# Will this change to a Trainium2 kernel pass its check?

The kernel runs 3 model parts in a row (ditxl, bertb, codegen350) on the 8 cores of one Trainium2 chip. It is written with Tile and Bass and kept as a source tree under src/, which a build step joins into one file. The check builds it, runs it in the instruction-level simulator with the race detector on, and compares the outputs with a reference. The source before the change passes.

## The change

~~~diff
--- a/src/bertb/qkv.py
+++ b/src/bertb/qkv.py
@@ -14,11 +14,12 @@
     k.dve.tensor_copy(t.b_cols[:], ps).then_inc(s.bc_dve, 1)
 def fixed(k):
     t, s, dve = k.t, k.s, k.dve
+    dve.memset(t.d_hid[64:, 4, :], 0.0).then_inc(s.bf_dve, 1)
     dve.wait_ge(s.op1_act, 6)
     for v in (t.b_qT0, t.b_qT1, t.b_kT0, t.b_kT1):
         dve.memset(v[64:128, :], 0.0).then_inc(s.bf_dve, 1)
     dve.memset(t.b_vA[:, :, :, c.E : c.E + 1], 1.0).then_inc(s.bf_dve, 1)
-    dve.wait_ge(s.bf_dve, 4)
+    dve.wait_ge(s.bf_dve, 5)
     for v in (t.b_kT0, t.b_kT1):
         dve.memset(v[c.AUG : c.AUG + 1, :], 1.0).then_inc(s.bf_dve, 1)
 def hand_over(k, p):
@@ -43,9 +44,9 @@
     into = lambda out: out.rearrange("p (i s b) -> p i s b", s=8, i=c.NT)
     ps = [k.bank(b)[:, : c.T] for b in BANKS]
     act.wait_ge(s.bc_dve, 1)
-    act.wait_ge(s.bf_dve, 7)
+    act.wait_ge(s.bf_dve, 8)
     dve.wait_ge(s.bc_dve, 1)
-    dve.wait_ge(s.bf_dve, 7)
+    dve.wait_ge(s.bf_dve, 8)
     act.wait_ge(s.bq_pe, 1)
     dve.wait_ge(s.bq_pe, 2)
     for h in range(2):
--- a/src/codegen350/ff.py
+++ b/src/codegen350/ff.py
@@ -19,19 +19,15 @@
     k.act.wait_ge(s.cf_pe, 1)
     for m in range(4):
         k.act.activation(t.c_hid[:, m, :], ps[:, m, :], ACT.Gelu_apprx_tanh, bias=t.b_cols[:, 62 + m : 63 + m]).then_inc(s.cf_act, 1)
-def share_start(k):
-    t, s, pe = k.t, k.s, k.pe
-    pe.wait_ge(s.cl_dve, 13)
-    for a in range(2):
-        o, at = k.bank(SHARE[a])[: c.B, :], slice(512 * a, 512 * a + 512)
-        pe.matmul(o, t.c_fr[:], t.c_bdn[:, at], start=True, stop=False, skip_group_check=True)
-        for i in range(4):
-            pe.matmul(o[:, 128 * i : 128 * i + 128], t.c_xm[:, (4 * a + i) % c.XC, :], t.ident[:], start=False, stop=False, skip_group_check=True)
+def own(k):
+    t = k.t
+    for arm in k.dve.switch_core_id(n=128):
+        k.dve.tensor_copy(t.c_xo[:], t.c_x[:, arm.logical % 8 % c.XC, :]).then_inc(k.s.cl_dve, 1)
 def share_down(k, a):
     o, at = k.bank(SHARE[a])[: c.B, :], slice(512 * a, 512 * a + 512)
     k.pe.wait_ge(k.s.cf_act, 4)
     for m in range(4):
-        k.pe.matmul(o, k.t.c_hid[:, m, :], k.t.c_wdn[:, m, at], start=False, stop=False, skip_group_check=True)
+        k.pe.matmul(o, k.t.c_hid[:, m, :], k.t.c_wdn[:, m, at], start=m == 0, stop=False, skip_group_check=True)
 def share(k):
     t, s, pe, act, dve = k.t, k.s, k.pe, k.act, k.dve
     pe.wait_ge(s.cs_dve, 10)
@@ -52,9 +48,12 @@
 def finish(k):
     t, s, pe, dve, pool = k.t, k.s, k.pe, k.dve, k.pool
     ps = k.bank(SUM)[: c.B, :128]
+    pe.wait_ge(s.cl_dve, 13)
+    pe.matmul(ps, t.c_xo[:], t.ident[:], start=True, stop=False)
+    pe.matmul(ps, t.ones[0:1, : c.B], t.c_bdn[:], start=False, stop=False)
     pe.wait_ge(s.x_part, exchange.RECV)
     for r in range(8):
-        last = pe.matmul(ps, t.ident[: c.B, : c.B], t.c_pr[:, r, :], start=r == 0, stop=r == 7)
+        last = pe.matmul(ps, t.ident[: c.B, : c.B], t.c_pr[:, r, :], start=False, stop=r == 7)
     last.then_inc(s.cf_pe, 1)
     dve.wait_ge(s.cf_pe, 4)
     dve.tensor_copy(t.c_blk[:], ps).then_inc(s.cf_dve, 1)
--- a/src/codegen350/plan.py
+++ b/src/codegen350/plan.py
@@ -9,7 +9,7 @@
         at,
         ("c_rot", [128, 128], BF, f, z), ("c_rot4", [128, 4, 128], BF, f, z), ("c_swap", [128, 64, 2], BF, f, z), ("c_row", [1, 2, 128], F32, f, z), ("c_cs", [1, 2, 16], BF, f, z),
         ("c_one", [1, 1], F32, f, z), ("c_csc", [128, 2], F32, f, z), ("c_hrow", [1, 2, 128], BF, f, z),
-        ("c_first", [128, 1], F32, f, z), ("c_fr", [1, B], BF, f, z), ("c_bdn", [1, D], BF, f, z),
+        ("c_bdn", [1, 128], BF, f, z),
     )
 def key(at, i, first):
     return run(at, (f"c_k{i}", CACHE, BF, first, "cattn"))
@@ -35,7 +35,7 @@
         ("c_z", [64, 2, B], BF, "cqkv", "cattn"), ("c_sb", [128, 2, B], BF, "cattn", "cattn"), ("c_nm", [B, 2], F32, "cattn", "cattn"),
         ("c_nmax", [B, 2], BF, "cattn", "cattn"), ("c_mrow", [1, 2, B], BF, "cattn", "cattn"), ("c_p", [128, 4, B], BF, f, "cattn"),
         ("c_ps", [128, 2, B], F32, "cattn", "cattn"), ("c_dd", [128, 2, B], F32, "cattn", "cattn"), ("c_u", [64, 2, B], F32, "cattn", "cattn"), ("c_mix", [128, 2, B], BF, "cattn", "cout"),
-        ("c_hid", [128, 4, B], BF, "cattn", "cout"), ("c_xm", x, BF, "cqkv", "cout"), ("c_part", [B, D], BF, "cout", "cout"),
+        ("c_hid", [128, 4, B], BF, "cattn", "cout"), ("c_xo", h, BF, "cqkv", "cout"), ("c_part", [B, D], BF, "cout", "cout"),
         ("c_pr", [B, 8, 128], BF, "cqkv", "cout"), ("c_blk", [B, 128], BF, "cout", "cout"), ("c_y", [B, 8, 128], BF, "cqkv", "cout"),
     )
 
--- a/src/codegen350/qkv.py
+++ b/src/codegen350/qkv.py
@@ -23,9 +23,6 @@
     t, m = k.t, ln(k)
     variance(k, m, 1), scaled(k, m, 1)
     affine(k, m, 1, t.c_hT[:], t.b_cols[:, 46:54], t.b_cols[:, 54:62], [j % c.XC for j in range(c.KC)])
-def own(k):
-    t = k.t
-    k.dve.tensor_scalar(t.c_xm[:], t.c_x[:], t.c_first[:], None, ALU.mult).then_inc(k.s.cl_dve, 1)
 def products(k):
     t, s, pe, dve, act = k.t, k.s, k.pe, k.dve, k.act
     for i, n in enumerate("qkv"):
--- a/src/codegen350/rot.py
+++ b/src/codegen350/rot.py
@@ -1,10 +1,4 @@
 from src.common.kernel import ALU
-def ranks(k):
-    t, s, dve = k.t, k.s, k.dve
-    for arm in dve.switch_core_id(n=128):
-        one = 1.0 if arm.logical % 8 == 0 else 0.0
-        dve.memset(t.c_first[:], one).then_inc(s.cr_dve, 1)
-        dve.memset(t.c_fr[:], one).then_inc(s.cr_dve, 1)
 def masks(k):
     t, s, dve = k.t, k.s, k.dve
     for out, value in (
@@ -15,7 +9,7 @@
 def rows(k):
     t, s, dve = k.t, k.s, k.dve
     dve.wait_ge(s.rows_c, 48)
-    dve.wait_ge(s.cr_dve, 10)
+    dve.wait_ge(s.cr_dve, 8)
     for h in range(2):
         for odd in range(2):
             at = slice(64 * h + odd, 64 * h + 32, 2)
@@ -23,7 +17,7 @@
             dve.tensor_scalar(t.c_row[:, 1, at], t.c_cs[:, 1, :], -1.0 if odd else 1.0, None, ALU.mult).then_inc(s.cr_dve, 1)
 def rotation(k, bank):
     t, s, dve, pe = k.t, k.s, k.dve, k.pe
-    pe.wait_ge(s.cr_dve, 18)
+    pe.wait_ge(s.cr_dve, 16)
     ps = k.bank(bank)[:, 0:2]
     for i in range(2):
         last = pe.matmul(ps[:, i : i + 1], t.c_row[:, i, :], t.c_one[:], start=True, stop=True)
@@ -33,16 +27,16 @@
     dve.tensor_copy(t.c_csc[:], ps).then_inc(s.cr_dve, 1)
     dve.tensor_copy(t.c_swap[:, :, 0], pairs[:, :, 1]).then_inc(s.cr_dve, 1)
     dve.tensor_copy(t.c_swap[:, :, 1], pairs[:, :, 0]).then_inc(s.cr_dve, 1)
-    dve.wait_ge(s.cr_dve, 21)
+    dve.wait_ge(s.cr_dve, 19)
     dve.tensor_scalar(t.c_swap[:], t.c_swap[:], t.c_csc[:, 1:2], None, ALU.mult).then_inc(s.cr_dve, 1)
-    dve.wait_ge(s.cr_dve, 22)
+    dve.wait_ge(s.cr_dve, 20)
     swapped = t.c_swap[:].rearrange("p a two -> p (a two)")
     dve.scalar_tensor_tensor(t.c_rot[:], t.ident[:], t.c_csc[:, 0:1], swapped, ALU.mult, ALU.add).then_inc(s.cr_dve, 1)
-    dve.wait_ge(s.cr_dve, 23)
+    dve.wait_ge(s.cr_dve, 21)
     for i in range(4):
         h, r = i // 2, i % 2
         dve.tensor_copy(t.c_rot4[:, i, 64 * r : 64 * r + 64], t.c_rot[:, 64 * h : 64 * h + 64]).then_inc(s.cr_dve, 1)
 def zeros(k):
     k.dve.memset(k.t.c_p[:], 0.0).then_inc(k.s.cr_dve, 1)
-COLUMNS, ROT = 19, 27
+COLUMNS, ROT = 17, 25
 
--- a/src/common/exchange.py
+++ b/src/common/exchange.py
@@ -2,7 +2,7 @@
 RECV = 16
 SENT = 16
 TO0 = 4
-LAST = {"sent": 3, "sent_m1": 1, "sent_mix": 2, "sent_h2": 3, "sent_h2b": 3, "sent_hand": 2, "sent_bmix": 1, "sent_hc": 1, "sent_ff": 6, "sent_x1": 1, "sent_pair": 1}
+LAST = {"sent": 2, "sent_m1": 1, "sent_m2": 1, "sent_mix": 2, "sent_h2": 3, "sent_h2b": 3, "sent_hand": 2, "sent_bmix": 1, "sent_hc": 1, "sent_ff": 6, "sent_x1": 1, "sent_pair": 1}
 def all_sent(k, engine):
     for name, n in LAST.items():
         engine.wait_ge(getattr(k.s, name), n * SENT)
--- a/src/common/sems.py
+++ b/src/common/sems.py
@@ -1,6 +1,6 @@
 from src.common.stream import NAMES as STREAM
 COMMON = (
-    "su_pool su_fix enda got0 got1 end end2 late_q late_u late_f late_v sent sent_m1 sent_mix sent_h2 sent_h2b sent_hand sent_bmix sent_hc sent_ff sent_x1 sent_pair sent0 own0 sent1 "
+    "su_pool su_fix enda got0 got1 end end2 late_q late_u late_f late_v sent sent_m1 sent_m2 sent_mix sent_h2 sent_h2b sent_hand sent_bmix sent_hc sent_ff sent_x1 sent_pair sent0 own0 sent1 "
     "own1 sent2 own2 at_pe at_max at_row at_exp at_pv at_mix"
 ).split()
 DITXL = (
--- a/src/ditxl/down.py
+++ b/src/ditxl/down.py
@@ -2,6 +2,7 @@
 from src.common.kernel import ALU
 from src.common.stream import landed
 from src.ditxl import config as c
+from src.ditxl.qkv import FIXED
 BANKS = ((0, 4, 5), (2, 3, 1))
 SUM_BANKS = ((6, 7, 6), (3, 6, 7))
 def down(k, u, first, last_chunk):
@@ -10,16 +11,18 @@
         if u == 0:
             landed(k, pe, "d_wdn")
             pe.wait_ge(s.op1_act, 6)
+            pe.wait_ge(s.bf_dve, 1)
+            pe.wait_ge(s.su_fix, FIXED)
         else:
             dve.wait_ge(s.sent_ff, 3 * exchange.SENT)
     for m in range(first, last_chunk):
         if m >= 3:
             pe.wait_ge(s.dn_dve, 9 * u + m - 2)
         ps = k.bank(BANKS[u][m % 3])[:, :384]
-        for j, n in enumerate(c.CHUNKS):
+        for j in range(5):
             if m == 0:
                 pe.wait_ge(s.up_act, 5 * u + j + 1)
-            mm = pe.matmul(ps, t.d_wdn[:n, j, 128 * m : 128 * m + 128], t.d_hid[:n, j, :], start=j == 0, stop=j == 4)
+            mm = pe.matmul(ps, t.d_wdn[:, j, 128 * m : 128 * m + 128], t.d_hid[:, j, :], start=j == 0, stop=j == 4)
         mm.then_inc(s.dn_pe, 1)
         dve.wait_ge(s.dn_pe, 9 * u + m + 1)
         dve.tensor_copy(t.d_part[:, :, m, :], ps.rearrange("p (s l) -> p s l", s=8)).then_inc(s.dn_dve, 1)
--- a/src/ditxl/heads.py
+++ b/src/ditxl/heads.py
@@ -30,5 +30,6 @@
     pe.wait_ge(s.qv_act, 2)
     attn.second_half(
         k, a, {("T0", 0): lambda: mod.second_sums(k, bank), ("T0", 1): lambda: mod.second_rest(k, bank),
-               ("T0", 3): lambda: (columns.second_biases(k), mod.second_rows(k, bank)), ("row1",): lambda: pe.wait_ge(s.md_dve, 9)})
+               ("T0", 3): lambda: (columns.second_biases(k), mod.second_rows(k, bank)), ("row1",): lambda: pe.wait_ge(s.md_dve, 9),
+               **{("T1", 2 + i): lambda i=i: mod.second_sum(k, a.o_banks[0], i) for i in range(4)}})
 
--- a/src/ditxl/mod.py
+++ b/src/ditxl/mod.py
@@ -42,13 +42,15 @@
     dve.wait_ge(s.md_pe, pe_at + 2)
     dve.tensor_copy(out[:], ps[:n, :128]).then_inc(s.md_dve, 1)
     k.pool.wait_ge(s.md_dve, dve_at + 2)
-def total(k, bank, n, every, sem, dve_at):
+def total(k, bank, n, every, sem, dve_at, senders=range(8)):
     t, s, pe = k.t, k.s, k.pe
-    pe.wait_ge(sem, exchange.RECV)
-    pe.wait_ge(s.md_dve, dve_at + 2)
-    for r in range(8):
+    if senders[0] == 0:
+        pe.wait_ge(sem, exchange.RECV)
+        pe.wait_ge(s.md_dve, dve_at + 2)
+    for r in senders:
         last = pe.matmul(k.bank(bank)[:, :n], every[:, r, :], t.ident_f[:n, :n], start=r == 0, stop=r == 7)
-    last.then_inc(s.md_pe, 1)
+    if senders[-1] == 7:
+        last.then_inc(s.md_pe, 1)
 def first(k, bank):
     t, ps = k.t, k.bank(bank)
     sums(k, ps, t.d_wm1, range(c.M1), "d_wm1")
@@ -83,11 +85,13 @@
 def second_rows(k, bank):
     t = k.t
     rows(k, k.bank(bank), c.M2, t.d_m2, t.d_m2r, 4, 7)
-    exchange.gather(k, t.d_m2a[:], t.d_m2r[:], k.s.x_m2, "R b f -> S b R f")
-def second_total(k, bank):
+    exchange.gather(k, t.d_m2a[:], t.d_m2r[:], k.s.x_m2, "R b f -> S b R f", k.s.sent_m2)
+def second_sum(k, bank, i):
+    if i == 0:
+        k.pe.wait_ge(k.s.at_mix, 2)
+    total(k, bank, c.M2, k.t.d_m2a, k.s.x_m2, 7, range(2 * i, 2 * i + 2))
+def second_values(k, bank):
     t, s, dve = k.t, k.s, k.dve
-    k.pe.wait_ge(s.at_mix, 2)
-    total(k, bank, c.M2, t.d_m2a, s.x_m2, 7)
     b = t.d_cols
     dve.wait_ge(s.md_pe, 7)
     dve.wait_ge(s.co_dve, 3)
--- a/src/ditxl/qkv.py
+++ b/src/ditxl/qkv.py
@@ -7,12 +7,12 @@
 def fixed(k):
     t, s, pool = k.t, k.s, k.pool
     todo = [(t.d_vA[:, :, :, c.E : c.E + 1], 1.0)] + [(v[64:128, :], 0.0) for v in (t.d_qT0, t.d_kT0, t.d_qT1, t.d_kT1)]
-    todo += [(v[c.AUG : c.AUG + 1, :], 1.0) for v in (t.d_kT0, t.d_kT1)]
+    todo += [(v[c.AUG : c.AUG + 1, :], 1.0) for v in (t.d_kT0, t.d_kT1)] + [(t.d_wdn[64:, 4, :], 0.0)]
     pool.wait_ge(s.su_pool, 9)
     for i, (out, value) in enumerate(todo):
         pool.wait_ge(s.su_fix, i)
         pool.memset(out, value).then_inc(s.su_fix, 1)
-FIXED = 7
+FIXED = 8
 def tokens(k):
     t, s, pe = k.t, k.s, k.pe
     pe.wait_ge(s.w_q, 16)
--- a/src/main.py
+++ b/src/main.py
@@ -17,6 +17,7 @@
         spec[layer + "_b_up"] = (ALL,)
         spec[layer + "_w_down"] = (ALL, None)
     spec["bertb_w_up"], spec["bertb_b_up"], spec["bertb_w_down"] = (None, "hbm"), ("hbm",), ("hbm", None)
+    spec["codegen350_b_down"] = (ALL,)
     spec["codegen350_w_o"] = (ALL, None)
     spec["codegen350_k_past"] = (None, ALL, None, None)
     spec["codegen350_v_past"] = (None, ALL, None, None)
--- a/src/plan.py
+++ b/src/plan.py
@@ -46,8 +46,8 @@
 LOADED = {"late_f": {"c_wdn", "c_wo"}, "late_v": {"c_v0", "c_v1", "c_v2", "c_v3"}}
 LATE = LOADED["late_f"] | LOADED["late_v"]
 NEW = {"c_nmax", "c_mrow", "c_ps", "c_dd", "c_u", "c_mix", "c_part"}
-SUM = {"c_pr", "c_blk", "c_y", "ident"}
-FIRST = {n for n, *_ in PLAN} - LATE - NEW - SUM | {"ident"}
-SECOND = NEW | LATE | {"c_sb", "c_nm", "c_p", "c_xm", "c_z", "c_v", "c_hid", "c_hrow", "c_fr", "c_bdn", "c_pr", "ones", "ident"}
+SUM = {"c_pr", "c_blk", "c_y", "c_xo", "c_bdn", "ones", "ident"}
+FIRST = {n for n, *_ in PLAN} - LATE - NEW - SUM | {"ident", "ones", "c_xo", "c_bdn"}
+SECOND = NEW | LATE | {"c_sb", "c_nm", "c_p", "c_z", "c_v", "c_hid", "c_hrow", "c_pr", "ones", "ident"}
 SECOND |= {"d_wdn", "d_hid", "d_part", "d_pr1", "d_mod", "d_r", "d_y", "d_out"}
 
--- a/src/schedule.py
+++ b/src/schedule.py
@@ -35,7 +35,7 @@
     heads.run(k)
     oproj.send_mix(k)
     own.own_rows(k, 6)
-    mod.second_total(k, 4)
+    mod.second_values(k, 4)
     own.residual(k, 6)
     oproj.turn(k, 0), oproj.project(k, 0)
     bqkv.columns(k, 7)
@@ -46,6 +46,7 @@
     oproj.project(k, 1, 1)
     k.pe.wait_ge(k.s.op0_act, 5)
     keys.turns(k, 0, (6, 7, 3))
+    warm(k, 4, 5)
     up.up(k, 0, 0, 2)
     oproj.ln2_start(k, 1)
     keys.turned(k, k.pe, 3)
@@ -57,12 +58,10 @@
     down.residual(k, 0)
     down.down(k, 0, 0, 3), down.send(k, 0, 0)
     down.down(k, 0, 3, 6), down.send(k, 0, 1)
-    down.down(k, 0, 6, 7)
+    down.down(k, 0, 6, 9)
     down.total(k, 0, 0), bqkv.hand_over(k, 0)
-    down.down(k, 0, 7, 8)
-    down.total(k, 0, 1), bqkv.hand_over(k, 1)
-    down.down(k, 0, 8, 9), down.send(k, 0, 2)
-    rot.ranks(k), rot.masks(k), rot.rows(k)
+    down.total(k, 0, 1), bqkv.hand_over(k, 1), down.send(k, 0, 2)
+    rot.masks(k), rot.rows(k)
     up.late(k, 0, 1), up.gelu(k, 1, 0, 1)
     k.act.preload_act_table_set("natural_log_exp_and_others")
     rot.rotation(k, 3)
@@ -105,7 +104,6 @@
     down.send(k, 1, 0), down.send(k, 1, 1)
     down.down(k, 1, 6, 7)
     keys.turned(k, k.pe, 8)
-    down.residual(k, 1)
 def codegen350(k):
     cqkv.ln_start(k)
     down.down(k, 1, 7, 8)
@@ -119,7 +117,7 @@
     k.pe.wait_ge(k.s.ro_act, 2)
     cqkv.products(k)
     keys.back(k, 9, 5), keys.back(k, 11, 1)
-    cqkv.own(k)
+    cff.own(k), down.residual(k, 1)
     k.act.preload_act_table(ACT.Gelu_apprx_tanh)
     k.pe.wait_ge(k.s.dn_dve, 17)
     cff.up(k, 0, 2)
@@ -133,7 +131,6 @@
     down.down(k, 1, 8, 9), down.send(k, 1, 2)
     scores.row(k)
     scores.exps(k)
-    cff.share_start(k)
     k.pe.wait_ge(k.s.dn_dve, 18)
     scores.values(k)
     cff.share_down(k, 0), cff.share_down(k, 1)
--- a/src/stream_order.py
+++ b/src/stream_order.py
@@ -7,6 +7,7 @@
     d.first(k)
     d.second(k)
     b.first(k)
+    wait(s.sent_m2, SENT)
     g.keys(k, 2), g.keys(k, 3)
     wait(s.sent_mix, 2 * SENT)
     b.up(k, 0), b.up(k, 1)
@@ -17,14 +18,13 @@
     g.keys(k, 1)
     wait(s.bo_pe, 3)
     g.qkv(k)
+    wait(s.sent_x1, SENT)
     g.values(k, 2)
-    wait(s.sent_x1, SENT)
+    wait(s.sent_pair, SENT)
     g.values(k, 1)
-    wait(s.sent_pair, SENT)
-    g.values(k, 3)
     wait(s.sent_hc, SENT)
     g.ff(k, 0)
-    g.values(k, 0)
+    g.values(k, 3), g.values(k, 0)
     g.ff(k, 1), g.out(k)
     wait(s.late_v, 64)
 
~~~

## Review

The schedule fixes the program order of every engine. The question here is which calls stand around the places in the first 80 lines of src/schedule.py where the diff moves, adds or replaces calls, among them second_values, warm and down.

~~~text
$ cat -n src/schedule.py | sed -n '1,80p'
1	from concourse import mybir
2	from src.bertb import ff, qkv as bqkv
3	from src.bertb import heads as bheads
4	from src.bertb import load as bload
5	from src.bertb import oproj as boproj
6	from src.bertb import out as bout
7	from src.codegen350 import ff as cff
8	from src.codegen350 import keys, rot, scores
9	from src.codegen350 import qkv as cqkv
10	from src import stream_order as stream
11	from src.codegen350 import load as gload
12	from src.codegen350.load import COUNTS
13	from src.plan import FIRST, LOADED, SECOND, SUM
14	from src.common import exchange, setup
15	from src.common.warm import warm
16	from src.ditxl import columns, down, heads, ln1, load, mod, oproj, out, own, qkv, up
17	BF, ACT = mybir.dt.bfloat16, mybir.ActivationFunctionType
18	def first_vectors(k):
19	    mod.silu(k)
20	    load.short_rows(k)
21	    columns.first_biases(k, 6)
22	    mod.first(k, 7)
23	    load.late_rows(k), load.rows(k), bload.rows(k), gload.rows(k)
24	def start(k):
25	    k.act.preload_act_table_set("exp_and_others")
26	    setup.constants(k)
27	    load.early(k)
28	    qkv.fixed(k)
29	    mod.cond(k, 7)
30	    k.act.preload_act_table_set("natural_log_exp_and_others")
31	    ln1.ln1(k, lambda: first_vectors(k), lambda: mod.first_total(k, 7))
32	    mod.first_columns(k, 7)
33	    mod.apply_first(k)
34	def ditxl(k):
35	    heads.run(k)
36	    oproj.send_mix(k)
37	    own.own_rows(k, 6)
38	    mod.second_total(k, 4)
39	    own.residual(k, 6)
40	    oproj.turn(k, 0), oproj.project(k, 0)
41	    bqkv.columns(k, 7)
42	    oproj.turn(k, 1)
43	    oproj.ln2_start(k, 0)
44	    oproj.project(k, 1, 0, 1)
45	    oproj.ln2_end(k, 0), oproj.send_h2(k, 0)
46	    oproj.project(k, 1, 1)
47	    k.pe.wait_ge(k.s.op0_act, 5)
48	    keys.turns(k, 0, (6, 7, 3))
49	    up.up(k, 0, 0, 2)
50	    oproj.ln2_start(k, 1)
51	    keys.turned(k, k.pe, 3)
52	    up.up(k, 0, 2)
53	    oproj.ln2_end(k, 1), oproj.send_h2(k, 1)
54	    k.act.preload_act_table(ACT.Gelu_apprx_tanh)
55	    up.up(k, 1), up.up(k, 2)
56	    bqkv.fixed(k)
57	    down.residual(k, 0)
58	    down.down(k, 0, 0, 3), down.send(k, 0, 0)
59	    down.down(k, 0, 3, 6), down.send(k, 0, 1)
60	    down.down(k, 0, 6, 7)
61	    down.total(k, 0, 0), bqkv.hand_over(k, 0)
62	    down.down(k, 0, 7, 8)
63	    down.total(k, 0, 1), bqkv.hand_over(k, 1)
64	    down.down(k, 0, 8, 9), down.send(k, 0, 2)
65	    rot.ranks(k), rot.masks(k), rot.rows(k)
66	    up.late(k, 0, 1), up.gelu(k, 1, 0, 1)
67	    k.act.preload_act_table_set("natural_log_exp_and_others")
68	    rot.rotation(k, 3)
69	def bertb(k):
70	    bqkv.products(k), bqkv.empty(k)
71	    k.pe.wait_ge(k.s.cr_dve, rot.COLUMNS)
72	    late = lambda m, bank, *span: lambda: up.late(k, m, bank, *span)
73	    bheads.run(k, lambda: (down.total(k, 0, 2), boproj.residual(k)), {
74	        ("q",): late(1, 2, 0, 3), ("v",): late(1, 2, 3, 6), ("T0", 0): late(1, 2, 6), ("T0", 1): late(2, 3, 0, 2), ("T0", 2): late(2, 3, 2, 4), ("row",): late(2, 3, 4, 7), ("T1", 0): late(2, 3, 7),
75	    })
76	    boproj.send_mix(k, 8)
77	    k.pe.wait_ge(k.s.at_mix, 8)
78	    k.pe.wait_ge(k.s.up_act, 6)
79	    keys.turns(k, 3, (6, 7, 1))
80	    boproj.project(k)
~~~

The diff shows down waiting on bf_dve 1 and su_fix. The question is how src/ditxl/down.py orders its engines.

~~~text
$ cat -n src/ditxl/down.py | sed -n '1,52p'
1	from src.common import exchange
2	from src.common.kernel import ALU
3	from src.common.stream import landed
4	from src.ditxl import config as c
5	BANKS = ((0, 4, 5), (2, 3, 1))
6	SUM_BANKS = ((6, 7, 6), (3, 6, 7))
7	def down(k, u, first, last_chunk):
8	    t, s, pe, dve = k.t, k.s, k.pe, k.dve
9	    if first == 0:
10	        if u == 0:
11	            landed(k, pe, "d_wdn")
12	            pe.wait_ge(s.op1_act, 6)
13	        else:
14	            dve.wait_ge(s.sent_ff, 3 * exchange.SENT)
15	    for m in range(first, last_chunk):
16	        if m >= 3:
17	            pe.wait_ge(s.dn_dve, 9 * u + m - 2)
18	        ps = k.bank(BANKS[u][m % 3])[:, :384]
19	        for j, n in enumerate(c.CHUNKS):
20	            if m == 0:
21	                pe.wait_ge(s.up_act, 5 * u + j + 1)
22	            mm = pe.matmul(ps, t.d_wdn[:n, j, 128 * m : 128 * m + 128], t.d_hid[:n, j, :], start=j == 0, stop=j == 4)
23	        mm.then_inc(s.dn_pe, 1)
24	        dve.wait_ge(s.dn_pe, 9 * u + m + 1)
25	        dve.tensor_copy(t.d_part[:, :, m, :], ps.rearrange("p (s l) -> p s l", s=8)).then_inc(s.dn_dve, 1)
26	def send(k, u, p):
27	    t, s, f = k.t, k.s, slice(3 * p, 3 * p + 3)
28	    k.pool.wait_ge(s.dn_dve, 9 * u + 3 * p + 3)
29	    exchange.scatter(k, (t.d_pr0, t.d_pr1)[u][:, :, f, :], t.d_part[:, :, f, :], getattr(s, f"x_ff_{u}{p}"), "R p S m l -> S p R m l", s.sent_ff)
30	def residual(k, u):
31	    t, dve = k.t, k.dve
32	    dve.tensor_tensor(t.d_r[:, u], t.d_r[:, u], t.d_mbd[:].unsqueeze(2).to_broadcast([128, c.KC, c.L]), ALU.add).then_inc(k.s.rd_dve, 1)
33	def total(k, u, p):
34	    t, s, pe, dve = k.t, k.s, k.pe, k.dve
35	    ps = k.bank(SUM_BANKS[u][p])[:, : 3 * c.L]
36	    f = slice(3 * p, 3 * p + 3)
37	    pe.wait_ge(getattr(s, f"x_ff_{u}{p}"), exchange.RECV)
38	    if u == 0:
39	        pe.wait_ge(s.up_act, 5)
40	    else:
41	        pe.wait_ge(s.dn_dve, 18)
42	    if p == 2 and u == 0:
43	        pe.wait_ge(s.rd_dve, 4)
44	    for r in range(8):
45	        mm = pe.matmul(ps, t.ident[:], (t.d_pr0, t.d_pr1)[u][:, r, f, :], start=r == 0, stop=r == 7)
46	    mm.then_inc(s.rd_pe, 1)
47	    dve.wait_ge(s.rd_pe, 3 * u + p + 1)
48	    if p == 0:
49	        dve.wait_ge(s.rd_dve, 10 * u + 1)
50	    for m in range(3):
51	        j = 3 * p + m
52	        dve.scalar_tensor_tensor(t.d_y[:, u, j, :], ps[:, c.L * m : c.L * m + c.L], t.d_mod[:, 3, j : j + 1], t.d_r[:, u, j, :], ALU.mult, ALU.add).then_inc(s.rd_dve, 1)
~~~

Open hazards: the d_hid memset without its op1_act wait, warm on bank 4, and bank 4 in second_sum. The diff splits second_total into second_sum inside the attention callbacks and second_values. The question is at which point src/common/attn.py runs the callbacks ("T1", 2 + i), and how the second half ends, with the increments of at_mix and the readers of the o banks.

~~~text
$ cat -n src/common/attn.py | sed -n '81,128p'
81	def pv(k, a, h, i):
82	    s, pe, n = k.s, k.pe, a.n
83	    pe.wait_ge(s.at_exp, a.b["exp"] + h * n + i + 1)
84	    w = a.e + 1
85	    o = k.bank(a.o_banks[h])
86	    for j in range(n):
87	        last = pe.matmul(o[:, w * j : w * j + w], a.pT[:, h, i, 128 * j : 128 * j + 128], a.vA[:, i, h, :w], start=i == 0 and j == 0, stop=i == n - 1, skip_group_check=True)
88	    if i == n - 1:
89	        last.then_inc(s.at_pv, 1)
90	def finish(k, a, h):
91	    s, dve, n, w = k.s, k.dve, a.n, a.e + 1
92	    o = k.bank(a.o_banks[h])[:, : n * w].rearrange("p (j w) -> p j w", w=w)
93	    dve.wait_ge(s.at_pv, a.b["pv"] + h + 1)
94	    if h == 1:
95	        dve.wait_ge(s.at_mix, a.b["mix"] + 2)
96	    dve.reciprocal(a.rec[:], o[:, :, a.e : a.e + 1]).then_inc(s.at_mix, 1)
97	    dve.wait_ge(s.at_mix, a.b["mix"] + 2 * h + 1)
98	    dve.tensor_mul(a.mix[:, :, a.e * h : a.e * h + a.e], o[:, :, : a.e], a.rec[:].to_broadcast([128, n, a.e])).then_inc(s.at_mix, 1)
99	def second_half(k, a, hooks):
100	    n = a.n
101	    at = lambda *p: p in hooks and hooks[p]()
102	    row(k, a, 0, 1)
103	    empty_row(k, a, 0, 1, k.act)
104	    for i in range(n):
105	        s_tile(k, a, 1, i)
106	        maximum(k, a, 1, i)
107	        t_tile(k, a, 0, i)
108	        exp(k, a, 0, i)
109	        at("T0", i)
110	        if i:
111	            pv(k, a, 0, i - 1)
112	    at("row1")
113	    row(k, a, 1, 0)
114	    empty_row(k, a, 1, 0, k.dve)
115	    pv(k, a, 0, n - 1)
116	    row(k, a, 1, 1)
117	    empty_row(k, a, 1, 1, k.dve)
118	    at("row")
119	    for i in range(n):
120	        t_tile(k, a, 1, i)
121	        exp(k, a, 1, i)
122	        at("T1", i)
123	        if i:
124	            pv(k, a, 1, i - 1)
125	        else:
126	            finish(k, a, 0)
127	    pv(k, a, 1, n - 1)
128	    finish(k, a, 1)
~~~

The callbacks in the diff use a.o_banks[0], while second_values keeps bank 4 from the schedule. The question is which banks src/ditxl/heads.py assigns.

~~~text
$ cat -n src/ditxl/heads.py | sed -n '1,33p'
1	from src.common import attn
2	from src.ditxl import config as c
3	from src.ditxl import columns, mod, qkv
4	def heads(k):
5	    t = k.t
6	    zero = dict(pe=0, max=0, row=0, exp=0, pv=0, mix=0)
7	    return attn.Heads(c.NT, c.E, c.AUG, c.SCALE, (0, 2, 6), (4, 5), (t.d_qT0, t.d_qT1), (t.d_kT0, t.d_kT1), t.d_vA, t.d_pT, t.d_nmax, t.d_rec, t.d_mix, zero)
8	def run(k):
9	    a, s, pe = heads(k), k.s, k.pe
10	    tile = lambda i: (attn.s_tile(k, a, 0, i), attn.maximum(k, a, 0, i))
11	    bank = a.o_banks[1]
12	    qkv.tokens(k)
13	    columns.columns(k, 4)
14	    qkv.turn(k, 0)
15	    qkv.empty_turn(k, k.act, 0, 0), qkv.empty_turn(k, k.dve, 1, 0)
16	    qkv.turn(k, 1)
17	    qkv.empty_turn(k, k.act, 0, 1), qkv.empty_turn(k, k.act, 1, 1)
18	    pe.wait_ge(s.qt_dve, 1)
19	    tile(0)
20	    pe.wait_ge(s.qt_act, 2)
21	    tile(1)
22	    pe.wait_ge(s.qt_act, 3)
23	    tile(2)
24	    pe.wait_ge(s.co_dve, 1)
25	    qkv.v(k, 0)
26	    tile(3), tile(4), tile(5)
27	    qkv.v(k, 1)
28	    attn.row(k, a, 0, 0)
29	    attn.empty_row(k, a, 0, 0, k.act)
30	    pe.wait_ge(s.qv_act, 2)
31	    attn.second_half(
32	        k, a, {("T0", 0): lambda: mod.second_sums(k, bank), ("T0", 1): lambda: mod.second_rest(k, bank),
33	               ("T0", 3): lambda: (columns.second_biases(k), mod.second_rows(k, bank)), ("row1",): lambda: pe.wait_ge(s.md_dve, 9)})
~~~

attn.py line 98 raises at_mix to 2 on DVE at T1 step 0, and heads.py line 7 gives o_banks (4, 5), so bank 4 in second_values matches. The question is what warm does on bank 4 and with which arguments.

~~~text
$ cat -n src/common/warm.py | sed -n '1,4p'
1	def warm(k, bank, n):
2	    rhs = k.t.ident[:].unsqueeze(1).to_broadcast([128, 4, 128])
3	    for _ in range(n):
4	        k.pe.matmul(k.bank(bank), k.t.ident[:], rhs, start=True, stop=True)
~~~

The new warm on bank 4 stands after oproj.project and keys.turns. The question is which banks src/ditxl/oproj.py uses.

~~~text
$ cat -n src/ditxl/oproj.py | sed -n '1,64p'
1	from src.common import exchange
2	from src.common.kernel import ALU, BF
3	from src.common.norm_t import Norm, affine, center, copies, mean_pe, scaled, variance
4	from src.common.stream import landed
5	from src.ditxl import config as c
6	TURN = (0, 4)
7	GROUP = ((1, 2, 3), (5, 0, 4))
8	STATS = ((6, 7), (5, 0))
9	def send_mix(k):
10	    t, s = k.t, k.s
11	    k.pool.wait_ge(s.at_mix, 4)
12	    for u, h in enumerate(c.HALVES):
13	        exchange.scatter(k, t.d_mr[:, u], t.d_mix[64 * h : 64 * h + 64], (s.x_mix0, s.x_mix1)[u], "R (S a) j f -> S (a j) R f", s.sent_mix)
14	def sems(k, u):
15	    s = k.s
16	    return ((s.op0_pe, s.op0_dve, s.op0_act), (s.op1_pe, s.op1_dve, s.op1_act))[u]
17	def turn(k, u):
18	    t, s, pe, dve = k.t, k.s, k.pe, k.dve
19	    op_pe, op_dve, _ = sems(k, u)
20	    mr = t.d_mr[:, u].rearrange("p r f -> p (r f)")
21	    ps = k.bank(TURN[u], dt=BF)[:, : c.KC * c.L].rearrange("p (f l) -> p f l", l=c.L)
22	    pe.wait_ge((s.x_mix0, s.x_mix1)[u], exchange.RECV)
23	    for f in range(c.KC):
24	        last = pe.transpose(ps[:, f, :], mr[:, 128 * f : 128 * f + 128], t.ident[: c.L, : c.L])
25	    last.then_inc(op_pe, 1)
26	    dve.wait_ge(op_pe, 1)
27	    dve.tensor_tensor(t.d_mT[:, u], ps, t.d_cols[:, c.B_V : c.B_V + 9].unsqueeze(2).to_broadcast([128, c.KC, c.L]), ALU.add).then_inc(op_dve, 1)
28	def project(k, u, first=0, last_group=3):
29	    t, pe, dve = k.t, k.pe, k.dve
30	    op_pe, op_dve, _ = sems(k, u)
31	    if first == 0:
32	        pe.wait_ge(op_dve, 1)
33	        if u == 0:
34	            landed(k, pe, "d_wo")
35	    for g in range(first, last_group):
36	        out = k.bank(GROUP[u][g])
37	        for m in range(3):
38	            f = 3 * g + m
39	            for j in range(c.KC):
40	                last = pe.matmul(out[:, c.L * m : c.L * m + c.L], t.d_wo[:, j, 128 * f : 128 * f + 128], t.d_mT[:, u, j, :], start=j == 0, stop=j == c.KC - 1)
41	        last.then_inc(op_pe, 1)
42	        dve.wait_ge(op_pe, 2 + g)
43	        for m in range(3):
44	            f = 3 * g + m
45	            last = dve.scalar_tensor_tensor(t.d_r[:, u, f, :], out[:, c.L * m : c.L * m + c.L], t.d_mod[:, 0, f : f + 1], t.d_xb[:, u, f, :], ALU.mult, ALU.add)
46	        last.then_inc(op_dve, 1)
47	def ln2(k, u):
48	    t = k.t
49	    base = {"pe": 4, "dve": 1, "act": 0}
50	    return Norm(t.d_r[:, u], t.d_rb[:, u], t.d_c[:, u], t.d_sq[:, u], t.d_rstd[:, u], t.d_t[:, u], t.eps6[:], c.D, STATS[u], sems(k, u), base)
51	def ln2_start(k, u):
52	    m = ln2(k, u)
53	    copies(k, m, 3), mean_pe(k, m, 3), center(k, m, 3)
54	def ln2_end(k, u):
55	    m, t = ln2(k, u), k.t
56	    variance(k, m, 3), scaled(k, m, 3), affine(k, m, 3, t.d_h2[:, u], t.d_mod[:, 2, :], t.d_mod[:, 1, :])
57	def send_h2(k, u):
58	    t, s = k.t, k.s
59	    for p in range(c.PIECES):
60	        k.pool.wait_ge(sems(k, u)[1], 6 + 3 * p + 3)
61	        if p and u == 0:
62	            k.pool.wait_ge(s.sent_h2, exchange.SENT * p)
63	        f = slice(3 * p, 3 * p + 3)
64	        exchange.gather(k, (t.d_h2a0, t.d_h2a1)[u][:, :, f, :], t.d_h2[:, u, f, :], getattr(s, f"x_h2_{u}{p}"), "R p k l -> S p R k l", (s.sent_h2, s.sent_h2b)[u])
~~~

oproj.py line 7 puts group 2 of half 1 in bank 4; DVE reads it at line 45, raising op1_dve at line 46, and warm(k, 4, 5) follows. Does keys.turns hold PE until that read ends?

~~~text
$ cat -n src/codegen350/keys.py | sed -n '1,37p'
1	from src.common.kernel import BF
2	from src.common.stream import landed
3	from src.codegen350 import config as c
4	GROUPS = c.B // c.GROUP
5	def tile(k, b):
6	    t = k.t
7	    return (t.c_k0, t.c_k1, t.c_k2, t.c_k3)[b // c.PIECE], b % c.PIECE
8	def key_t(k, b):
9	    v, i = tile(k, b)
10	    return v[:, i, :]
11	ORDER = (6, 7, 8, 9, 10, 11, 0, 1, 2, 3, 4, 5)
12	def up(k, r, bank):
13	    s, pe = k.s, k.pe
14	    first = c.GROUP * ORDER[r]
15	    v, i = tile(k, first)
16	    if i == 0:
17	        landed(k, pe, f"c_k{first // c.PIECE}")
18	    ps = k.bank(bank, dt=BF)
19	    for b in range(c.GROUP):
20	        last = pe.transpose(ps[:, 128 * b : 128 * b + 128], v[:, i + b, :], k.t.ident[:])
21	    last.then_inc(s.ck_pe, 1)
22	def back(k, r, bank):
23	    s, engine = k.s, (k.act, k.dve)[r % 2]
24	    v, i = tile(k, c.GROUP * ORDER[r])
25	    ps = k.bank(bank, dt=BF)
26	    engine.wait_ge(s.ck_pe, r + 1)
27	    out, src = v[:, i : i + c.GROUP, :], ps.rearrange("p (b n) -> p b n", n=128)
28	    if engine is k.act:
29	        engine.copy(out, src).then_inc(s.ck_act, 1)
30	    else:
31	        engine.tensor_copy(out, src).then_inc(s.ck_dve, 1)
32	def turns(k, first, banks):
33	    for i, bank in enumerate(banks):
34	        up(k, first + i, bank), back(k, first + i, bank)
35	def turned(k, engine, n):
36	    engine.wait_ge(k.s.ck_act, (n + 1) // 2)
37	    engine.wait_ge(k.s.ck_dve, n // 2)
~~~

The PE waits for op0_act 5 before keys.turns. The question is which ACT steps of src/common/norm_t.py make that count 5, and whether any of them follows the DVE reads of project(k, 1, 1).

~~~text
$ cat -n src/common/norm_t.py | sed -n '1,46p'
1	from src.common.kernel import ACT, ALU
2	class Norm:
3	    def __init__(self, r, rb, c, sq, rstd, t, eps, width, banks, sems, base, sums=None):
4	        self.r, self.rb, self.c, self.sq, self.rstd, self.t, self.eps, self.width = r, rb, c, sq, rstd, t, eps, width
5	        self.banks, self.pe, self.dve, self.act, self.base = banks, *sems, base
6	        self.chunks, self.tokens = r.shape[1], r.shape[2]
7	        self.sums = list(range(self.chunks)) if sums is None else sums
8	def copies(k, m, groups):
9	    n = m.chunks // groups
10	    for g in range(groups):
11	        k.act.wait_ge(m.dve, m.base["dve"] + g + 1)
12	        k.act.copy(m.rb[:, n * g : n * g + n, :], m.r[:, n * g : n * g + n, :]).then_inc(m.act, 1)
13	def mean_pe(k, m, groups):
14	    n = m.chunks // groups
15	    ps = k.bank(m.banks[0])[:, : m.tokens]
16	    for i, j in enumerate(m.sums):
17	        if i < m.chunks and i % n == 0:
18	            k.pe.wait_ge(m.act, m.base["act"] + i // n + 1)
19	        last = k.pe.matmul(ps, k.t.ones[:], m.rb[:, j, :], start=i == 0, stop=i == len(m.sums) - 1)
20	    last.then_inc(m.pe, 1)
21	def center(k, m, groups):
22	    shape = [128, m.chunks, m.tokens]
23	    ps = k.bank(m.banks[0])[:, : m.tokens].unsqueeze(1).to_broadcast(shape)
24	    k.dve.wait_ge(m.pe, m.base["pe"] + 1)
25	    k.dve.wait_ge(m.dve, m.base["dve"] + groups)
26	    k.dve.scalar_tensor_tensor(m.c, ps, 1.0 / m.width, m.r, ALU.mult, ALU.subtract, reverse1=True).then_inc(m.dve, 1)
27	    k.act.wait_ge(m.dve, m.base["dve"] + groups + 1)
28	    k.act.activation(m.sq, m.c, ACT.Square, scale=float(m.width) ** -0.5).then_inc(m.act, 1)
29	def variance(k, m, groups):
30	    ps = k.bank(m.banks[1])[:, : m.tokens]
31	    k.pe.wait_ge(m.act, m.base["act"] + groups + 1)
32	    for i, j in enumerate(m.sums):
33	        last = k.pe.matmul(ps, k.t.ones[:], m.sq[:, j, :], start=i == 0, stop=i == len(m.sums) - 1)
34	    last.then_inc(m.pe, 1)
35	    k.act.wait_ge(m.pe, m.base["pe"] + 2)
36	    k.act.activation(m.rstd, ps, ACT.Ln, bias=m.eps).then_inc(m.act, 1)
37	    k.act.wait_ge(m.act, m.base["act"] + groups + 2)
38	    k.act.activation(m.rstd, m.rstd, ACT.Exp, scale=-0.5).then_inc(m.act, 1)
39	def scaled(k, m, groups):
40	    k.dve.wait_ge(m.act, m.base["act"] + groups + 3)
41	    k.dve.tensor_mul(m.t, m.c, m.rstd.unsqueeze(1).to_broadcast([128, m.chunks, m.tokens])).then_inc(m.dve, 1)
42	def affine(k, m, groups, out, gain, bias, of=None):
43	    k.dve.wait_ge(m.dve, m.base["dve"] + groups + 2)
44	    for j in range(out.shape[1]):
45	        i = j if of is None else of[j]
46	        k.dve.tensor_scalar(out[:, j, :], m.t[:, i, :], gain[:, j : j + 1], bias[:, j : j + 1], ALU.mult, ALU.add).then_inc(m.dve, 1)
~~~

keys.py lines 12 to 21 give PE only the landed wait before its transposes, and norm_t.py line 36 is the fifth op0_act step; neither follows the DVE read. The question is whether k.bank in src/common/kernel.py maps bank 4 to the same PSUM bytes.

~~~text
$ cat -n src/common/kernel.py | sed -n '1,19p'
1	from types import SimpleNamespace
2	from concourse import mybir
3	from src.common.arena import BANK, place_all
4	from src.common.stream import NAMES as STREAM
5	BF, F32 = mybir.dt.bfloat16, mybir.dt.float32
6	ALU, ACT, AX = mybir.AluOpType, mybir.ActivationFunctionType, mybir.AxisListType
7	class Kernel:
8	    def __init__(self, tc, ins, outs, sems, plan, psum):
9	        nc = tc.nc
10	        self.tc, self.nc, self.ins, self.outs = tc, nc, ins, outs
11	        self.pe, self.act, self.dve, self.pool, self.sp = nc.tensor, nc.scalar, nc.vector, nc.gpsimd, nc.sync
12	        self.s = SimpleNamespace(**{n: tc.alloc_semaphore(n) for n in sems})
13	        self.t = place_all(nc, plan)
14	        self.psum = psum
15	        self.ring = [getattr(self.s, n) for n in STREAM]
16	        self.issued, self.counts, self.landed = 0, [0] * len(STREAM), {}
17	    def bank(self, b, n=1, dt=F32):
18	        v = self.psum[:, b * BANK : (b + n) * BANK]
19	        return v if dt == F32 else v.bitcast(dt)
~~~

The diff renumbers cr_dve waits. The question is whether masks in src/codegen350/rot.py gives 8 increments without ranks.

~~~text
$ cat -n src/codegen350/rot.py | sed -n '1,47p'
1	from src.common.kernel import ALU
2	def ranks(k):
3	    t, s, dve = k.t, k.s, k.dve
4	    for arm in dve.switch_core_id(n=128):
5	        one = 1.0 if arm.logical % 8 == 0 else 0.0
6	        dve.memset(t.c_first[:], one).then_inc(s.cr_dve, 1)
7	        dve.memset(t.c_fr[:], one).then_inc(s.cr_dve, 1)
8	def masks(k):
9	    t, s, dve = k.t, k.s, k.dve
10	    for out, value in (
11	        (t.c_rot4[:], 0.0), (t.c_row[:, 0, :], 1.0), (t.c_row[:, 1, :], 0.0), (t.c_one[:], 1.0), (t.c_hrow[:, 0, 0:64], 1.0), (t.c_hrow[:, 1, 64:128], 1.0),
12	        (t.c_hrow[:, 0, 64:128], 0.0), (t.c_hrow[:, 1, 0:64], 0.0),
13	    ):
14	        dve.memset(out, value).then_inc(s.cr_dve, 1)
15	def rows(k):
16	    t, s, dve = k.t, k.s, k.dve
17	    dve.wait_ge(s.rows_c, 48)
18	    dve.wait_ge(s.cr_dve, 10)
19	    for h in range(2):
20	        for odd in range(2):
21	            at = slice(64 * h + odd, 64 * h + 32, 2)
22	            dve.tensor_copy(t.c_row[:, 0, at], t.c_cs[:, 0, :]).then_inc(s.cr_dve, 1)
23	            dve.tensor_scalar(t.c_row[:, 1, at], t.c_cs[:, 1, :], -1.0 if odd else 1.0, None, ALU.mult).then_inc(s.cr_dve, 1)
24	def rotation(k, bank):
25	    t, s, dve, pe = k.t, k.s, k.dve, k.pe
26	    pe.wait_ge(s.cr_dve, 18)
27	    ps = k.bank(bank)[:, 0:2]
28	    for i in range(2):
29	        last = pe.matmul(ps[:, i : i + 1], t.c_row[:, i, :], t.c_one[:], start=True, stop=True)
30	    last.then_inc(s.cr_pe, 1)
31	    pairs = t.ident[:].rearrange("p (a two) -> p a two", two=2)
32	    dve.wait_ge(s.cr_pe, 1)
33	    dve.tensor_copy(t.c_csc[:], ps).then_inc(s.cr_dve, 1)
34	    dve.tensor_copy(t.c_swap[:, :, 0], pairs[:, :, 1]).then_inc(s.cr_dve, 1)
35	    dve.tensor_copy(t.c_swap[:, :, 1], pairs[:, :, 0]).then_inc(s.cr_dve, 1)
36	    dve.wait_ge(s.cr_dve, 21)
37	    dve.tensor_scalar(t.c_swap[:], t.c_swap[:], t.c_csc[:, 1:2], None, ALU.mult).then_inc(s.cr_dve, 1)
38	    dve.wait_ge(s.cr_dve, 22)
39	    swapped = t.c_swap[:].rearrange("p a two -> p (a two)")
40	    dve.scalar_tensor_tensor(t.c_rot[:], t.ident[:], t.c_csc[:, 0:1], swapped, ALU.mult, ALU.add).then_inc(s.cr_dve, 1)
41	    dve.wait_ge(s.cr_dve, 23)
42	    for i in range(4):
43	        h, r = i // 2, i % 2
44	        dve.tensor_copy(t.c_rot4[:, i, 64 * r : 64 * r + 64], t.c_rot[:, 64 * h : 64 * h + 64]).then_inc(s.cr_dve, 1)
45	def zeros(k):
46	    k.dve.memset(k.t.c_p[:], 0.0).then_inc(k.s.cr_dve, 1)
47	COLUMNS, ROT = 19, 27
~~~

The PE waits before warm, op0_act 5 and the landed wait for keys, do not follow the DVE read of bank 4.

## Verdict

1. The change adds warm(k, 4, 5) on PE after keys.turns(k, 0, (6, 7, 3)), adds and drops memsets, and moves sums and loads.
2. oproj.py line 7 gives bank 4 to group 2 of half 1. DVE waits for op1_pe 4 (line 42) and reads the bank at line 45; line 46 then raises op1_dve to 4.
3. Before the change, down's first matmuls in banks 0 and 4 came after PE waited for op1_act 6 (down.py line 12). The ACT copies of that Norm wait for op1_dve (norm_t.py line 11), so the read was over.
4. Now PE passes op0_act 5, the Ln of half 0 (norm_t.py line 36), which does not depend on that read. keys.py lines 12 to 21 add the landed wait for keys, a DMA count. Warm then writes all of bank 4 with start=True. Nothing orders it after the DVE read, so this likely fires.
5. Closed: second_sum uses bank 4 after at_mix 2 (heads.py line 7, attn.py line 98). cr_dve gets 8 increments from masks (rot.py lines 10 to 14).
6. Still open: the d_hid memset, and hand_over, which was not read. They weigh less than bank 4.

Forecast: data race.

## The check

~~~text
tile_stack_ditxl_bertb_codegen350.py: 43 modules, 1911 lines
E   concourse.bass_interp.WorkerRaceCondition: Worker process crashed during simulation: 1 (exit code 1), 2 (exit code 1), 3 (exit code 1), 4 (exit code 1), 5 (exit code 1), 6 (exit code 1), 7 (exit code 1), 8 (exit code 1)
E   Worker 1 raised bass_rust.PsumBankConflict: PSUM bank conflict (core 0): DVE READ(banks) and the earlier PE WRITE(banks) both use PSUM bank 4, partitions 0-31, and nothing orders them: the earlier instruction is PE instruction #699 and engine DVE is only synchronized with PE instructions through #673. Two engines may not access one 2048-byte PSUM bank within the same 32-partition quadrant at the same time, reads included and whether or not their bytes overlap (here partitions 0-127 on PE and 0-127 on DVE): the bank is one single-ported RAM per partition and the hardware does not arbitrate. On trn2 the NEFF runs to completion and NRT reports TRAINIUM_NC_ERROR_TYPE_PSUM_COLLISION (NRT_EXEC_COMPLETED_WITH_ERR, code 1004), a colliding read can return corrupted data and a colliding Activation or DVE write is mostly dropped; measured for every pairing of a PE write, an Activation read or write and a DVE read or write in one block, clean across quadrants and across banks. Order the two with a semaphore wait, or put them on different banks. (neuron-cc's scheduler fences such pairs, in a 
E   Prior Instruction I-2677 :  PE Matmult out=[dt.float32@banks_set+2048:[[4096, 128], [1, 512]]] in=[dt.bfloat16@timed_kernel/ident_94_set:[[128, 128], [0, 4], [1, 128]], dt.bfloat16@timed_kernel/ident_94_set:[[128, 128], [1, 128]]] start_tensor_calc=True stop_tensor_calc=True tile_size=(128, 128) tile_position=(0, 0)  layer=timed_kernel
E   Current Instruction I-2641 : DVE TensorScalarPtr wait:S[op1_pe]>=4 out=[dt.float32@timed_kernel/d_r_182_set+720:[[864, 128], [1, 48]]] in=[dt.float32@banks_set+2048:[[4096, 128], [1, 48]], dt.float32@timed_kernel/d_mod_115_set+6:[[36, 128], [1, 1]], dt.float32@timed_kernel/d_xb_171_set+720:[[864, 128], [1, 48]]] op0=AluOpType.mult reverse0=False op1=AluOpType.add reverse1=False apply_transpose=False is_tensor_scalar_addr=False is_scalar_tensor_tensor=True is_tensor_tensor_scan=False negate_second_output=False  layer=timed_kernel
E   Prior WRITE AP: PhysicalAccessPattern(ap=[[4096, 128], [1, 512]], offset=2048, dtype=dt.float32, dynamic_ap_info=None, memref='banks', memsetref='banks_set', shape_register=None, bass_ap=None)
E   Current READ AP: PhysicalAccessPattern(ap=[[4096, 128], [1, 48]], offset=2048, dtype=dt.float32, dynamic_ap_info=None, memref='banks', memsetref='banks_set', shape_register=None, bass_ap=None)
E   Prior Instruction Traceback:
E     File "test_sim_stack_ditxl_bertb_codegen350.py", line 1161, in test_tile_stack_ditxl_bertb_codegen350
E       _rtest()
E     File "test_sim_stack_ditxl_bertb_codegen350.py", line 867, in test_tile_stack_ditxl_bertb_codegen350
E       _ret = tile_stack_ditxl_bertb_codegen350_kernel(tc, ins, outs)
E     File "src/main.py:29, in tile_stack_ditxl_bertb_codegen350_kernel
E       schedule__program(k)
E     File "src/schedule.py:157, in schedule__program
E       schedule__ditxl(k)
E     File "src/schedule.py:49, in schedule__ditxl
E       common_warm__warm(k, 4, 5)
E     File "src/common/warm.py:4, in common_warm__warm
E       k.pe.matmul(k.bank(bank), k.t.ident[:], rhs, start=True, stop=True)
E   Current Instruction Traceback:
E     File "test_sim_stack_ditxl_bertb_codegen350.py", line 1161, in test_tile_stack_ditxl_bertb_codegen350
E       _rtest()
E     File "test_sim_stack_ditxl_bertb_codegen350.py", line 867, in test_tile_stack_ditxl_bertb_codegen350
E       _ret = tile_stack_ditxl_bertb_codegen350_kernel(tc, ins, outs)
E     File "src/main.py:29, in tile_stack_ditxl_bertb_codegen350_kernel
E       schedule__program(k)
E     File "src/schedule.py:157, in schedule__program
E       schedule__ditxl(k)
E     File "src/schedule.py:46, in schedule__ditxl
E       ditxl_oproj__project(k, 1, 1)
E     File "src/ditxl/oproj.py:45, in ditxl_oproj__project
E       last = dve.scalar_tensor_tensor(t.d_r[:, u, f, :], out[:, ditxl_config__L * m : ditxl_config__L * m + ditxl_config__L], t.d_mod[:, 0, f : f + 1], t.d_xb[:, u, f, :], common_kernel__ALU.mult, common_kernel__ALU.add)
E   (The other workers' errors are in this exception's `raised`, and on stderr.)
1 failed
~~~

## Finding the cause

The run named bank 4: warm wrote it before DVE read it, so the forecast held. Left open were the d_hid memset, and hand_over. Which lines wait for md_ha or list banks?

~~~text
$ grep -rnE 'md_ha|BANKS? *=|BANKS\b.*=|k\.bank\(1|GROUP *=|TURN *=|STATS *=' src
src/ditxl/down.py:6:BANKS = ((0, 4, 5), (2, 3, 1))
src/ditxl/down.py:7:SUM_BANKS = ((6, 7, 6), (3, 6, 7))
src/ditxl/mod.py:78:            act.activation(t.d_hT[:, j, :], t.d_xT[:, j, :], ACT.Identity, bias=sh, scale=sc).then_inc(s.md_ha, 1)
src/ditxl/up.py:5:BANKS = (1, 2, 3, 6, 7)
src/ditxl/up.py:15:            last = pe.matmul(k.bank(BANKS[m])[:n, :384], t.d_wup[:, j, 128 * m : 128 * m + n], t.d_h2a0[:, :, j, :], start=j == 0, stop=j == c.KC - 1)
src/ditxl/qkv.py:4:TILE_BANK = (6, 7, 0, 1, 2, 3)
src/ditxl/qkv.py:5:V_BANK = (4, 5)
src/ditxl/qkv.py:6:TURN_BANK = ((6, 0), (2, 6))
src/ditxl/qkv.py:21:        pe.wait_ge((s.md_h, s.md_h, s.md_ha)[j % 3], (2 * (j // 3) + 1, 2 * (j // 3) + 2, j // 3 + 1)[j % 3])
src/ditxl/out.py:4:BANKS = ((6, 7), (1, 2))
src/ditxl/oproj.py:6:TURN = (0, 4)
src/ditxl/oproj.py:7:GROUP = ((1, 2, 3), (5, 0, 4))
src/ditxl/oproj.py:8:STATS = ((6, 7), (5, 0))
src/common/arena.py:4:BANK = 512
src/common/arena.py:5:BANKS = 8
src/common/sems.py:7:    "w_q w_v b1_pe b1_dve rows_m rows_1 rows_d co_pe co_dve md_pe md_act md_dve md_h md_ha x_m1 x_m2 sd_st sd_ag "
src/bertb/ff.py:6:UP, OWN, OTHER, STATS = (4, 5, 6), (0, 4), (7, 5), (6, 7)
src/bertb/qkv.py:6:BANKS = (0, 4, 5)
src/bertb/qkv.py:61:    ps = k.bank(BANKS[2], dt=BF)[:, : c.T]
src/bertb/heads.py:6:O_BANKS = (6, 7)
src/bertb/oproj.py:6:TURN, GROUP, STATS = 0, (4, 5), (6, 7)
src/codegen350/config.py:7:GROUP = 8
src/codegen350/qkv.py:6:BANKS = {"q": 4, "k": 6, "v": 7, "qr": 0, "kr": 6}
src/codegen350/qkv.py:7:STATS = (0, 4)
src/codegen350/qkv.py:40:    qr = k.bank(BANKS["qr"])[:, : 4 * c.B].rearrange("p (i b) -> p i b", i=4)
src/codegen350/qkv.py:41:    kr = k.bank(BANKS["kr"])[:, : 2 * c.B].rearrange("p (h b) -> p h b", h=2)
~~~

The bank question also needs the callers between project(k, 0) and the new warm. The question is whether columns(k, 7) and hand_over in src/bertb/qkv.py use any bank but the one passed, and what hand_over waits for.

~~~text
$ cat -n src/bertb/qkv.py | sed -n '1,65p'
1	from src.common import exchange
2	from src.common.kernel import ACT, ALU, BF
3	from src.common.stream import landed
4	from src.bertb import config as c
5	from src.bertb.load import ROW_DMAS
6	BANKS = (0, 4, 5)
7	def columns(k, bank):
8	    t, s, pe = k.t, k.s, k.pe
9	    pe.wait_ge(s.rows_b, 16 * ROW_DMAS)
10	    landed(k, pe, "b_wqkv")
11	    ps = k.bank(bank, dt=BF)[:, : c.ROWS]
12	    pe.transpose(ps, t.b_rows[:], t.ident[: c.ROWS, : c.ROWS]).then_inc(s.bc_pe, 1)
13	    k.dve.wait_ge(s.bc_pe, 1)
14	    k.dve.tensor_copy(t.b_cols[:], ps).then_inc(s.bc_dve, 1)
15	def fixed(k):
16	    t, s, dve = k.t, k.s, k.dve
17	    dve.memset(t.d_hid[64:, 4, :], 0.0).then_inc(s.bf_dve, 1)
18	    dve.wait_ge(s.op1_act, 6)
19	    for v in (t.b_qT0, t.b_qT1, t.b_kT0, t.b_kT1):
20	        dve.memset(v[64:128, :], 0.0).then_inc(s.bf_dve, 1)
21	    dve.memset(t.b_vA[:, :, :, c.E : c.E + 1], 1.0).then_inc(s.bf_dve, 1)
22	    dve.wait_ge(s.bf_dve, 5)
23	    for v in (t.b_kT0, t.b_kT1):
24	        dve.memset(v[c.AUG : c.AUG + 1, :], 1.0).then_inc(s.bf_dve, 1)
25	def hand_over(k, p):
26	    t, s = k.t, k.s
27	    f = slice(3 * p, 3 * p + 3)
28	    k.pool.wait_ge(s.rd_dve, 1 + 3 * p + 3)
29	    exchange.gather(k, t.b_xa[:, :, f, :], t.d_y[:, 0, f, :], (s.x_hand0, s.x_hand1)[p], "R p k l -> S p R k l", s.sent_hand)
30	def products(k):
31	    t, s, pe = k.t, k.s, k.pe
32	    pe.wait_ge(s.dn_dve, 9)
33	    for p in range(2):
34	        pe.wait_ge((s.x_hand0, s.x_hand1)[p], exchange.RECV)
35	        for i in range(3):
36	            ps = k.bank(BANKS[i])[:, : c.T]
37	            for j in range(3 * p, 3 * p + 3):
38	                last = pe.matmul(ps, t.b_wqkv[:, i, j, :], t.b_xa[:, :, j, :], start=j == 0, stop=j == c.KC - 1)
39	            if p == 1:
40	                last.then_inc(s.bq_pe, 1)
41	def empty(k):
42	    t, s, act, dve = k.t, k.s, k.act, k.dve
43	    order = lambda ps: ps.rearrange("p (s i b) -> p i s b", s=8, i=c.NT)
44	    into = lambda out: out.rearrange("p (i s b) -> p i s b", s=8, i=c.NT)
45	    ps = [k.bank(b)[:, : c.T] for b in BANKS]
46	    act.wait_ge(s.bc_dve, 1)
47	    act.wait_ge(s.bf_dve, 8)
48	    dve.wait_ge(s.bc_dve, 1)
49	    dve.wait_ge(s.bf_dve, 8)
50	    act.wait_ge(s.bq_pe, 1)
51	    dve.wait_ge(s.bq_pe, 2)
52	    for h in range(2):
53	        at = slice(64 * h, 64 * h + 64)
54	        act.activation(into((t.b_qT0, t.b_qT1)[h][:64, :]), order(ps[0][at]), ACT.Identity, bias=t.b_cols[:64, c.B_Q + h : c.B_Q + h + 1]).then_inc(s.bq_act, 1)
55	        dve.tensor_scalar(into((t.b_kT0, t.b_kT1)[h][:64, :]), order(ps[1][at]), t.b_cols[:64, c.B_K + h : c.B_K + h + 1], None, ALU.add).then_inc(s.bq_dve, 1)
56	    act.wait_ge(s.bq_pe, 3)
57	    act.copy(into(t.b_vT[:]), order(ps[2])).then_inc(s.bq_act, 1)
58	def turn_v(k):
59	    t, s, pe, act = k.t, k.s, k.pe, k.act
60	    pe.wait_ge(s.bq_act, 3)
61	    ps = k.bank(BANKS[2], dt=BF)[:, : c.T]
62	    for i in range(c.NT):
63	        last = pe.transpose(ps[:, 128 * i : 128 * i + 128], t.b_vT[:, 128 * i : 128 * i + 128], t.ident[:])
64	    last.then_inc(s.bq_pe, 1)
65	    act.wait_ge(s.bq_pe, 4)
~~~

The changed schedule now carries warm. The question is the exact line of warm in src/schedule.py and which calls surround it after the change.

~~~text
$ cat -n src/schedule.py | sed -n '34,66p'
34	def ditxl(k):
35	    heads.run(k)
36	    oproj.send_mix(k)
37	    own.own_rows(k, 6)
38	    mod.second_values(k, 4)
39	    own.residual(k, 6)
40	    oproj.turn(k, 0), oproj.project(k, 0)
41	    bqkv.columns(k, 7)
42	    oproj.turn(k, 1)
43	    oproj.ln2_start(k, 0)
44	    oproj.project(k, 1, 0, 1)
45	    oproj.ln2_end(k, 0), oproj.send_h2(k, 0)
46	    oproj.project(k, 1, 1)
47	    k.pe.wait_ge(k.s.op0_act, 5)
48	    keys.turns(k, 0, (6, 7, 3))
49	    warm(k, 4, 5)
50	    up.up(k, 0, 0, 2)
51	    oproj.ln2_start(k, 1)
52	    keys.turned(k, k.pe, 3)
53	    up.up(k, 0, 2)
54	    oproj.ln2_end(k, 1), oproj.send_h2(k, 1)
55	    k.act.preload_act_table(ACT.Gelu_apprx_tanh)
56	    up.up(k, 1), up.up(k, 2)
57	    bqkv.fixed(k)
58	    down.residual(k, 0)
59	    down.down(k, 0, 0, 3), down.send(k, 0, 0)
60	    down.down(k, 0, 3, 6), down.send(k, 0, 1)
61	    down.down(k, 0, 6, 9)
62	    down.total(k, 0, 0), bqkv.hand_over(k, 0)
63	    down.total(k, 0, 1), bqkv.hand_over(k, 1), down.send(k, 0, 2)
64	    rot.masks(k), rot.rows(k)
65	    up.late(k, 0, 1), up.gelu(k, 1, 0, 1)
66	    k.act.preload_act_table_set("natural_log_exp_and_others")
~~~

qkv.py line 21 of ditxl orders the ACT reads of d_xT before its later PE steps, and hand_over waits on rd_dve. Bank 1 is written at up.py line 15 directly after warm, and schedule.py line 49 is the line to change. Does warm on bank 1 pass the check?

The detector names PSUM bank 4: PE instruction 699, a matmul of warm(k, 4, 5) at schedule.py line 49, wrote it with no order against the DVE read at oproj.py line 45, which waits for op1_pe 4. Line 7 of oproj.py puts group 2 of half 1 in bank 4. PE finishes that group in project(k, 1, 1), passes op0_act 5, which concerns half 0, transposes keys into banks 6, 7 and 3, and warms bank 4 while DVE may still read it. The line added to schedule.py set it off. Bank 1 was last used in project(k, 0), and op0_act 5 follows the ACT copies, which wait for op0_dve 2 to 4 (norm_t.py line 11), so its DVE reads are over. The next PE matmul there is up with start=True at j == 0.

~~~diff
--- a/src/schedule.py
+++ b/src/schedule.py
@@ -46,7 +46,7 @@
     oproj.project(k, 1, 1)
     k.pe.wait_ge(k.s.op0_act, 5)
     keys.turns(k, 0, (6, 7, 3))
-    warm(k, 4, 5)
+    warm(k, 1, 5)
     up.up(k, 0, 0, 2)
     oproj.ln2_start(k, 1)
     keys.turned(k, k.pe, 3)
~~~

The conflict on bank 4 should be gone, since PE warms bank 1, which no engine reads between op0_act 5 and up. The rest of the change likely passes, with d_hid and SUM as the parts that have not yet run to the end.

~~~text
tile_stack_ditxl_bertb_codegen350.py: 43 modules, 1911 lines
Relative error of output 0 in the simulator: 2.491e-03
Relative error of output 1 in the simulator: 5.730e-03
Relative error of output 2 in the simulator: 7.262e-03
1 passed
~~~

## Why

The failure comes from warm(k, 4, 5), added to src/schedule.py. In src/ditxl/oproj.py, GROUP puts the last group of half 1 in PSUM bank 4, which DVE reads once op1_pe reaches 4. Before warm writes bank 4, PE waits for op0_act 5, which counts ACT steps of half 0, and for the key loads; neither follows that read. The run reported a PsumBankConflict for these two accesses. With only the warm bank changed to 1 the check passed, so the runs isolate this cause.

To carry away: before the change and in the version that passed, PE reused bank 4 in down behind op1_act 6 and bank 1 behind op0_act 5, counts that follow the DVE reads of those banks in project, whereas the write to bank 4 that failed stood behind the other half's count.

Read before the verdict: src/schedule.py:1-80, src/ditxl/down.py:1-52, src/common/attn.py:81-128, src/ditxl/heads.py:1-33, src/common/warm.py:1-4, src/ditxl/oproj.py:1-64, src/codegen350/keys.py:1-37, src/common/norm_t.py:1-46, src/common/kernel.py:1-19, src/codegen350/rot.py:1-47.
